# Will this change to a Trainium2 kernel pass its check?

The kernel runs 3 model parts in a row (switch, bloom560, glmedge) on the 8 cores of one Trainium2 chip. It is written with Tile and Bass and kept as a source tree under src/, which a build step joins into one file. The check builds it, runs it in the instruction-level simulator with the race detector on, and compares the outputs with a reference. The source before the change passes.

## The change

~~~diff
--- a/src/bloom560/outproj.py
+++ b/src/bloom560/outproj.py
@@ -20,7 +20,7 @@
     return ticks
 def norm(k, ticks):
     nc, a, pe, v, s, dve, act = k.nc, k.a, k.pe, k.nc.vector, k.nc.scalar, k.dve, k.act
-    warm(k, 3, 5)
+    warm(k, 3, 8)
     for i, (lo, hi) in enumerate(HALVES):
         pe.wait(v, ticks[i])
         last = v.bn_stats(out=a.st2[:, i, :], in_=a.ps[:, lo:hi])
--- a/src/bloom560/sections.py
+++ b/src/bloom560/sections.py
@@ -20,7 +20,7 @@
         k.act.wait(k.nc.scalar, k.act(k.nc.scalar.activation(k.a.y0b[:, 767:768], k.a.zeros[:, 0:1], ACTF.Copy)))
         rest(k, "back")
         load.load_up(k, (2,))
-        warm(k, 4, 4)
+        warm(k, 4, 7)
         ticks = combine.combine(k)
         summed = prepare.bias_sums(k)
         front.norm(k, *ticks)
--- a/src/common/softmax.py
+++ b/src/common/softmax.py
@@ -130,6 +130,7 @@
         self.exp(n - 1)
         self.turn(n - 2)
         self.copy(n - 2)
+        warm(self.k, 1, 2)
         self.turn(n - 1, slice(0, 1))
         self.mix(n - 3)
         self.turn(n - 1, slice(1, 2))
--- a/src/switch/experts.py
+++ b/src/switch/experts.py
@@ -63,17 +63,13 @@
 def expand(k, hid, done):
     nc, a, pe, dve = k.nc, k.a, k.pe, k.dve
     dve.wait(nc.tensor, hid[FT - 1])
-    for (lo, hi), ready, banks in zip(WIDE, (done[:2], done[2:]), ((5, 6), (3, 3))):
+    for (lo, hi), ready, banks in zip(WIDE, (done[:2], done[2:]), ((5, 6), (3, 2))):
         for c, tick in ready:
             c.wait(nc.tensor, tick)
         for h in range(2):
-            out = a.bank(banks[h])[:, (hi - lo) * h * (lo > 0) : (hi - lo) * (h * (lo > 0) + 1)]
+            out = a.bank(banks[h])[:, 0 : hi - lo]
             last = chain(nc, out, ((a.expand[:, s, h, :], a.eo[:, s, lo:hi]) for s in range(2)))
-            if lo == 0:
-                eng, c, copy = (nc.vector, dve, nc.vector.tensor_copy) if h else (nc.scalar, k.act, nc.scalar.copy)
-                pe.wait(eng, pe(last))
-                c(copy(a.back[:, h, lo:hi], out))
-        if lo:
-            pe.wait(nc.scalar, pe(last))
-            k.act(nc.scalar.copy(a.back[:, :, lo:hi], a.bank(3).rearrange("p (h f) -> p h f", h=2)))
+            eng, c, copy = (nc.vector, dve, nc.vector.tensor_copy) if h else (nc.scalar, k.act, nc.scalar.copy)
+            pe.wait(eng, pe(last))
+            c(copy(a.back[:, h, lo:hi], out))
 
--- a/src/switch/sections.py
+++ b/src/switch/sections.py
@@ -135,5 +135,5 @@
         for _ in aside:
             pass
         experts.expand(k, hid, experts.down(k, hid, tail, got_down))
-        warm(k, 2, 12)
+        warm(k, 2, 14)
 
~~~

## Review

The change moves the second-half expand from bank 3 to banks 3 and 2, and alters several warm calls. What does src/switch/experts.py do around expand, and which banks does down use?

~~~text
$ cat -n src/switch/experts.py | sed -n '1,80p'
1	from src.common.columns import six
2	from src.common.kernel import ACTF, ALU, chain
3	from src.switch.config import FT, KT, SLOTS
4	from src.switch.outproj import WIDE
5	def compaction(k):
6	    nc, a, pe = k.nc, k.a, k.pe
7	    ticks = []
8	    for bank, tiles in ((2, (0, 1)), (3, (2, 3)), (4, (4,)), (7, (5,))):
9	        outs = {t: a.bank(bank)[:, 256 * (t % 2) : 256 * (t % 2) + SLOTS] for t in tiles}
10	        for t in tiles:
11	            last = chain(nc, outs[t], ((a.sent_in[:, h, t::KT], a.compact[:, h, 0:SLOTS]) for h in range(2)))
12	        on_act = bank in (2, 4)
13	        eng, c = (nc.scalar, k.act) if on_act else (nc.vector, k.dve)
14	        pe.wait(eng, pe(last))
15	        for t in tiles:
16	            scale = six(a, "switch_g_m", t)
17	            ins = nc.scalar.activation(a.hc[:, t, :], outs[t], ACTF.Copy, scale=scale) if on_act else nc.vector.tensor_scalar_mul(a.hc[:, t, :], outs[t], scale)
18	            ticks.append((c, c(ins)))
19	    return ticks
20	def gate_up(k, ready, aside):
21	    nc, a, pe, dve, v, s = k.nc, k.a, k.pe, k.dve, k.nc.vector, k.nc.scalar
22	    ticks = []
23	    def arriving():
24	        for t, (c, tick) in enumerate(ready):
25	            c.wait(nc.tensor, tick)
26	            yield a.w_e_gate[:, t, 0::FT], a.hc[:, t, :]
27	    for m in range(FT):
28	        out, cols = a.bank((6, 5, 4, 7)[m % 4]), slice(m, None, FT)
29	        if m >= 4:
30	            dve.wait(nc.tensor, ticks[m - 4])
31	        if m:
32	            chain(nc, out[:, 0:SLOTS], ((a.w_e_gate[:, t, cols], a.hc[:, t, :]) for t in range(KT)))
33	        else:
34	            for t, (w, x) in enumerate(arriving()):
35	                nc.tensor.matmul(out[:, 0:SLOTS], w, x, start=t == 0, stop=t == KT - 1)
36	        tick = pe(chain(nc, out[:, 256 : 256 + SLOTS], ((a.w_e_up[:, t, cols], a.hc[:, t, :]) for t in range(KT))))
37	        pe.wait(s, tick)
38	        if m >= 2:
39	            dve.wait(s, ticks[m - 2])
40	        k.act.wait(v, k.act(s.activation(a.relu1[:, m % 2, :], out[:, 0:SLOTS], ACTF.Relu)))
41	        ticks.append(dve(v.tensor_tensor(a.hid1[:, m, 0:SLOTS], a.relu1[:, m % 2, :], out[:, 256 : 256 + SLOTS], op=ALU.mult)))
42	        next(aside, None)
43	    return ticks
44	def down(k, hid, zeros, got):
45	    nc, a, pe = k.nc, k.a, k.pe
46	    k.pool.wait(nc.tensor, zeros)
47	    done = []
48	    for (lo, hi), low, high in zip(WIDE, (2, 3), (4, 7)):
49	        first, second = a.bank(low)[:, 0 : hi - lo], a.bank(high)[:, 0 : hi - lo]
50	        for m in range(FT):
51	            k.dve.wait(nc.tensor, hid[m])
52	            if lo == 0 and m % 4 == 0:
53	                nc.tensor.wait_ge(*got[m // 4])
54	            last = nc.tensor.matmul(first, a.hid1[:, m, 0:128], a.w_e_down[:, m, lo:hi], start=m == 0, stop=m == FT - 1)
55	        pe.wait(nc.scalar, pe(last))
56	        done.append((k.act, k.act(nc.scalar.copy(a.eo[:, 0, lo:hi], first))))
57	        for m in range(FT):
58	            part = second[64 * (m % 2) : 64 * (m % 2) + 64, :]
59	            last = nc.tensor.matmul(part, a.hid1[:, m, 128:192], a.w_e_down[:, m, lo:hi], start=m < 2, stop=m >= FT - 2)
60	        pe.wait(nc.vector, pe(last))
61	        done.append((k.dve, k.dve(nc.vector.tensor_copy(a.eo[:, 1, lo:hi], second))))
62	    return done
63	def expand(k, hid, done):
64	    nc, a, pe, dve = k.nc, k.a, k.pe, k.dve
65	    dve.wait(nc.tensor, hid[FT - 1])
66	    for (lo, hi), ready, banks in zip(WIDE, (done[:2], done[2:]), ((5, 6), (3, 3))):
67	        for c, tick in ready:
68	            c.wait(nc.tensor, tick)
69	        for h in range(2):
70	            out = a.bank(banks[h])[:, (hi - lo) * h * (lo > 0) : (hi - lo) * (h * (lo > 0) + 1)]
71	            last = chain(nc, out, ((a.expand[:, s, h, :], a.eo[:, s, lo:hi]) for s in range(2)))
72	            if lo == 0:
73	                eng, c, copy = (nc.vector, dve, nc.vector.tensor_copy) if h else (nc.scalar, k.act, nc.scalar.copy)
74	                pe.wait(eng, pe(last))
75	                c(copy(a.back[:, h, lo:hi], out))
76	        if lo:
77	            pe.wait(nc.scalar, pe(last))
78	            k.act(nc.scalar.copy(a.back[:, :, lo:hi], a.bank(3).rearrange("p (h f) -> p h f", h=2)))
~~~

Lines 48 to 62 put down's outputs in banks 2, 4, 3, 7; expand waits at lines 67 and 68 for those copies. The old second half of back was copied by the scalar engine alone, now vector copies h=1. Hazards: readers of back that wait on act only, and later or warm users of bank 2. What follows expand in src/switch/sections.py?

~~~text
$ cat -n src/switch/sections.py | sed -n '60,139p'
60	        x.rstd(2)
61	        for i in (6, 7):
62	            x.square(i)
63	        x.rstd(3)
64	        for i in range(4, 8):
65	            x.scale(i)
66	            if i % 2:
67	                x.turn(i // 2)
68	        k.dve.wait(nc.gpsimd, k.dve.n)
69	        ones = k.pool(nc.gpsimd.memset(a.v1[:, :, :, 64:65], 1.0))
70	        late = constants.build(k)
71	        k.pool.wait(nc.gpsimd, k.pool(nc.gpsimd.memset(a.got1a[:], 0.0)))
72	        k.pool.wait(nc.gpsimd, k.pool(nc.gpsimd.memset(a.wo1[64:128, 4:8, :], 0.0)))
73	        prepare.zero(k)
74	        keys = [qkv.keys(k, 0, first_k, on_act=True)]
75	        k.pool.wait(nc.tensor, got_w[qkv.Q])
76	        first_q = qkv.project(k, qkv.Q, 0, x)
77	        for b in range(3):
78	            x.out(1, b)
79	        queries = qkv.queries(k, 0, first_q, on_act=True)
80	        second_k = qkv.project(k, qkv.K, 1, x)
81	        k.pool.wait(nc.tensor, got_w[qkv.V])
82	        qkv.project_v(k, 0, x, range(2))
83	        k.pool.wait(nc.vector, first)
84	        own = qkv.own(k, 0, queries)
85	        keys.append(qkv.keys(k, 1, second_k, on_act=True))
86	        for ticket in got_b:
87	            nc.vector.wait_ge(*ticket)
88	        attention.Attention(k, x, ones, {0: [*keys, (k.dve, own)]}, late).run()
89	def dispatch(k):
90	    a = k.a
91	    with section(
92	        k, "switch_dispatch",
93	        pe="ps ident selg compact xo got1a got1b wo1 sel h1 zeros below mown owner mine ones split blocks nrowb six eight sloperow",
94	        act="ps zeros junk_s rr h1",
95	        dve="ps gown mown rank sel pos16 selg gall mall sums mine owner split nrow nrowb cnt row16 val compact count comb expand h1 rr colv ba2 bx2",
96	    ):
97	        rest(k, "mix1b")
98	        bloom_load.load_qkv(k)
99	        masked = route.masks(k)
100	        outproj.begin(k)
101	        touch(k, pe="wo1", act="sent", dve="h1", bank=6, spare=5)
102	        counted = route.count(k, masked)
103	        outproj.project_own(k, 0)
104	        route.sender(k, counted)
105	        outproj.project_own(k, 1)
106	        route.gated(k)
107	        ready = route.receiver(k)
108	        outproj.select(k, outproj.project_shared(k))
109	        finished(k, k.act, "sent")
110	        finished(k, k.dve, "sent")
111	        warm(k, 6, 2)
112	        rows = columns.turn_rest(k, a.bank(7)[:, 420:])
113	        route.turn(k, ready)
114	        columns.copy_rest(k, a.bank(7)[:, 420:], rows)
115	        warm(k, 6, 6)
116	def expert(k):
117	    nc, a = k.nc, k.a
118	    with section(
119	        k, "switch_experts",
120	        pe="ps sent_in compact hc w_e_gate w_e_up hid1 w_e_down expand eo zeros",
121	        act="ps zeros colv hc relu1 eo back wraw2 wqkv2",
122	        dve="ps colv cnt ncmax flag hc relu1 hid1 eo back alibi2 wqkv2 wext2",
123	        pool="hid1 alibi2",
124	    ):
125	        touch(k, pe="compact", act="hc relu1", dve="hid1", spare=5)
126	        warm(k, 6, 5)
127	        tail = k.pool(nc.gpsimd.memset(a.hid1[:, :, experts.SLOTS :], 0.0))
128	        rest(k, "sent")
129	        got_down = load.load_expert(k, "down")
130	        bloom_load.load_out_projection(k)
131	        bloom_load.load_up(k, (0, 1))
132	        ready = experts.compaction(k)
133	        aside = chain(prepare.alongside(k), route.overflow(k))
134	        hid = experts.gate_up(k, ready, aside)
135	        for _ in aside:
136	            pass
137	        experts.expand(k, hid, experts.down(k, hid, tail, got_down))
138	        warm(k, 2, 12)
~~~

Expand now splits the second copy between scalar and vector. Which lines in src read or place back, and which lines call expand or define warm?

~~~text
$ grep -rnE '\bback\b|warm\(|def bank|\.expand\(' src
src/bloom560/sections.py:21:        rest(k, "back")
src/bloom560/sections.py:23:        warm(k, 4, 4)
src/bloom560/sections.py:40:        warm(k, 3, 6)
src/bloom560/sections.py:60:        warm(k, 2, 4)
src/bloom560/front.py:30:    warm(k, 4, 12)
src/bloom560/outproj.py:23:    warm(k, 3, 5)
src/bloom560/attention.py:12:        self.s, self.p, self.pt, self.nat, self.negm, self.rec, self.back = a.s2, a.p2, a.pt2, a.nat2, a.negm2, a.rec2, a.ident
src/switch/experts.py:75:                c(copy(a.back[:, h, lo:hi], out))
src/switch/experts.py:78:            k.act(nc.scalar.copy(a.back[:, :, lo:hi], a.bank(3).rearrange("p (h f) -> p h f", h=2)))
src/switch/sections.py:23:        warm(k, 3, 12)
src/switch/sections.py:44:        warm(k, 3, 5)
src/switch/sections.py:111:        warm(k, 6, 2)
src/switch/sections.py:115:        warm(k, 6, 6)
src/switch/sections.py:121:        act="ps zeros colv hc relu1 eo back wraw2 wqkv2",
src/switch/sections.py:122:        dve="ps colv cnt ncmax flag hc relu1 hid1 eo back alibi2 wqkv2 wext2",
src/switch/sections.py:126:        warm(k, 6, 5)
src/switch/sections.py:137:        experts.expand(k, hid, experts.down(k, hid, tail, got_down))
src/switch/sections.py:138:        warm(k, 2, 12)
src/switch/plan.py:27:        ("back", [2, 768], BF), ("relu1", [2, SLOTS], F32), end=A0 + 22_016,
src/switch/outproj.py:36:    warm(k, 6, 4)
src/switch/attention.py:12:        self.s, self.p, self.pt, self.nat, self.negm, self.rec, self.back = a.s1, a.p1, a.pt1, a.nat1, a.negm1, a.rec1, a.flip
src/switch/qkv.py:7:def tiles(half, back=False):
src/switch/qkv.py:9:    return (x[:, :, ::-1] if back else x).rearrange("p t (q i) -> p t q i", i=4)
src/switch/qkv.py:33:    nc, out, in_ = k.nc, tiles(k.a.qf1[:, 512 * n : 512 * n + 512], back=True), natural(k.a.bank(6 + n))
src/schedule.py:19:        exchange(k, [(a.back_in[:], a.back[:])], rearrange=ROWS, sizes=dict(j=16))
src/common/warm.py:2:def warm(k, bank, n):
src/common/arena.py:31:    def bank(self, b, n=1, dtype=F32):
src/common/exchange.py:24:            peer, back = (get_cc_xor_peer_info(x, 1, node_id_4=arm.node_id_4) for x in (arm.logical, arm.logical ^ 1))
src/common/exchange.py:28:                cc.wait_inc(sem, engines(back, in_).bit_count(), acquire=[out])
src/common/softmax.py:15:    key = values = s = p = pt = nat = negm = rec = back = None
src/common/softmax.py:37:            warm(k, 2 * (u % 2), 1)
src/common/softmax.py:102:            last = nc.tensor.transpose(turned[:, 128 * u : 128 * u + 128], self.nat[:, u, :], self.back[:])
src/common/softmax.py:137:        warm(self.k, 1, 1)
src/common/softmax.py:144:        warm(self.k, 1, 5)
~~~

Line 138 warms bank 2 directly after expand, and h=1 of the second half now lands in bank 2 with a vector copy after it. This is a hazard: does warm wait for anything, and what addresses does it write?

~~~text
$ cat -n src/common/warm.py | sed -n '1,40p'
1	from src.common.kernel import ACTF
2	def warm(k, bank, n):
3	    out = k.a.bank(bank) if isinstance(bank, int) else bank
4	    for _ in range(n):
5	        k.nc.tensor.matmul(out, k.a.zeros[:, 0:128], k.a.zeros[:], start=True, stop=True)
6	def touch(k, pe="", act="", dve="", bank=7, spare=6):
7	    nc, column = k.nc, k.a.first_column
8	    for name in pe.split():
9	        nc.tensor.matmul(k.a.bank(bank)[0:1, 0:1], column(name), k.a.zeros[:, 0:1], start=True, stop=True)
10	    for names, eng, c, row in ((act, nc.scalar, k.act, 0), (dve, nc.vector, k.dve, 32)):
11	        cells = [column(name) for name in names.split()] + ([] if spare is None else [k.a.bank(spare)[row : row + 1, 0:1]])
12	        for cell in cells:
13	            rows = slice(0, 128) if cell.shape[0] == 128 else slice(row, row + 1)
14	            last = eng.activation(cell, k.a.zeros[rows, 0:1], ACTF.Copy) if eng is nc.scalar else eng.memset(cell, 0.0)
15	        c.wait(eng, c(last))
16	    return k.dve.n
~~~

Line 31 of src/common/arena.py defines bank. What bytes of PSUM does a bank number address?

~~~text
$ cat -n src/common/arena.py | sed -n '1,60p'
1	from concourse import mybir
2	BF, F32, I32 = mybir.dt.bfloat16, mybir.dt.float32, mybir.dt.int32
3	SIZE = {BF: 2, F32: 4, I32: 4}
4	BYTES = 210_944
5	W0 = 0
6	WU2, WO2, WQ2 = 65_536, 131_072, 147_456
7	A0 = 158_208
8	C0 = 206_848
9	def nbytes(free, dtype):
10	    n = SIZE[dtype]
11	    for x in free:
12	        n *= x
13	    return n
14	class Arena:
15	    def __init__(self, tc, *plans):
16	        nc = tc.nc
17	        nc.alloc_sbuf_tensor("arena", [128, BYTES], mybir.dt.uint8)
18	        base = nc.sbuf_base - BYTES
19	        self.plan = {}
20	        for plan in plans:
21	            for name, (offset, free, dtype) in plan.items():
22	                assert name not in self.plan and offset % 32 == 0 and offset + nbytes(free, dtype) <= BYTES, name
23	                self.plan[name] = (offset, free, dtype)
24	                setattr(self, name, nc.alloc_sbuf_tensor_at(name, [128, *free], dtype, offset=base + offset))
25	        self.ps = nc.alloc_psum_tensor("ps", [128, 4096], F32)
26	    def first_column(self, name):
27	        column = getattr(self, name)[:]
28	        while len(column.shape) > 2:
29	            column = column[:, 0]
30	        return column[:, 0:1]
31	    def bank(self, b, n=1, dtype=F32):
32	        view = self.ps[:, 512 * b : 512 * (b + n)]
33	        return view if dtype == F32 else view.bitcast(dtype)
34	def stack(base, *items, end=BYTES):
35	    plan, at = {}, base
36	    for name, free, dtype in items:
37	        plan[name] = (at, free, dtype)
38	        at += -(-nbytes(free, dtype) // 32) * 32
39	    assert at <= end, (items[-1][0], at, end)
40	    return plan
~~~

The WIDE ranges set which bytes of bank 2 the vector copy reads. Where in src are WIDE and HALVES set, and to which values?

~~~text
$ grep -rnE '^(WIDE|HALVES)|def (section|touch|chain|rest|finished)\b|class ' src
src/bloom560/outproj.py:6:HALVES = ((0, 512), (512, 1024))
src/bloom560/attention.py:3:class Attention(Units):
src/bloom560/qkv.py:5:class Projection:
src/switch/front.py:12:class Tokens:
src/switch/outproj.py:6:WIDE = ((0, 512), (512, 768))
src/switch/attention.py:4:class Attention(Units):
src/common/warm.py:6:def touch(k, pe="", act="", dve="", bank=7, spare=6):
src/common/arena.py:14:class Arena:
src/common/stream.py:2:class Stream:
src/common/stream.py:28:def rest(k, name):
src/common/order.py:2:class Counter:
src/common/order.py:16:def finished(k, counter, *names, before=0):
src/common/order.py:19:def section(k, name, **uses):
src/common/exchange.py:14:class Relay:
src/common/exchange.py:78:class Rows:
src/common/exchange.py:101:class Blocks:
src/common/softmax.py:14:class Units:
src/common/kernel.py:8:class Kernel:
src/common/kernel.py:23:def chain(nc, out, pairs):
src/build.py:43:class Module:
src/build.py:112:            self.edit(n.lineno, line.index(n.name.encode(), line.index(b"class " if isinstance(n, ast.ClassDef) else b"def ", n.col_offset) + 4), n.name, self.prefix + n.name)
src/glmedge/mlp.py:7:class Fold:
~~~

The change also adds a warm call in src/common/softmax.py with bank 1 between copy and turn. Which accesses to bank 1 surround it, and what orders them?

~~~text
$ cat -n src/common/softmax.py | sed -n '14,93p'
14	class Units:
15	    key = values = s = p = pt = nat = negm = rec = back = None
16	    units = on_dve = ()
17	    fill = ()
18	    def __init__(self, k):
19	        self.k, self.t, self.last = k, {}, len(self.units) - 1
20	    def wait(self, engine, *key):
21	        counter, tick = self.t[key]
22	        counter.wait(engine, tick)
23	    def place(self, u):
24	        return self.units[u][1] % 4
25	    def mixed(self, u):
26	        return (6 + u // 4 % 2 if u < self.last else 7 - u // 4 % 2), self.place(u)
27	    def halves(self, u):
28	        n = self.units[u][2] // 128
29	        mid = (n + 1) // 2 if u == self.last else n
30	        return [(i, lo, hi, bank) for i, lo, hi, bank in ((0, 0, mid, 4 + u % 2), (1, mid, n, 0)) if lo < hi]
31	    def score(self, u):
32	        k, nc, (head, tile, n) = self.k, self.k.nc, self.units[u]
33	        if u >= 2:
34	            self.wait(nc.tensor, "max", u - 2)
35	        out = k.a.bank(2 * (u % 2), 2)
36	        if u in self.fill:
37	            warm(k, 2 * (u % 2), 1)
38	        for x in range(0, n, 512):
39	            last = nc.tensor.matmul(out[:, x : min(n, x + 512)], self.q(head, tile), self.key[:, x : min(n, x + 512)], start=True, stop=True)
40	        self.t["score", u] = k.pe, k.pe(last)
41	    def maximum(self, u):
42	        k, v, (head, tile, n) = self.k, self.k.nc.vector, self.units[u]
43	        self.wait(v, "score", u)
44	        if u >= 2:
45	            self.wait(v, "exp", u - 2, 0)
46	        self.t["max", u] = k.dve, k.dve(v.tensor_tensor_reduce(
47	            out=self.s[:, u % 2, 0:n], in0=k.a.bank(2 * (u % 2), 2)[:, 0:n], in1=self.bias(head, tile, n), scale=-1.0, scalar=3.0e38,
48	            op0=ALU.add, op1=ALU.min, accum_out=self.negm[:, u : u + 1],
49	        ))
50	    def exp(self, u):
51	        k, s = self.k, self.k.nc.scalar
52	        self.wait(s, "max", u)
53	        if u >= 2:
54	            self.wait(s, "turn", u - 2, 0)
55	        for i, lo, hi, _ in self.halves(u):
56	            x = slice(128 * lo, 128 * hi)
57	            self.t["exp", u, i] = k.act, k.act(s.activation(self.p[:, u % 2, x], self.s[:, u % 2, x], ACTF.Exp, bias=self.negm[:, u : u + 1], scale=-1.0))
58	    def turn(self, u, only=slice(None)):
59	        k, nc = self.k, self.k.nc
60	        for i, lo, hi, bank in self.halves(u)[only]:
61	            self.wait(nc.tensor, "exp", u, i)
62	            if u >= 2:
63	                self.wait(nc.tensor, *(("max", u - 1) if i else ("copy", u - 2, 0)))
64	            for j in range(lo, hi):
65	                last = nc.tensor.transpose(k.a.bank(bank, dtype=BF)[:, 128 * (j - lo) : 128 * (j - lo) + 128], self.weights(self.p[:, u % 2, :], j), k.a.ident[:])
66	            self.t["turn", u, i] = k.pe, k.pe(last)
67	    def copy(self, u):
68	        k, nc = self.k, self.k.nc
69	        on_dve = u in self.on_dve or u == self.last
70	        eng, c, copy = (nc.vector, k.dve, nc.vector.tensor_copy) if on_dve else (nc.scalar, k.act, nc.scalar.copy)
71	        for i, lo, hi, bank in self.halves(u):
72	            self.wait(eng, "turn", u, i)
73	            if u >= 2 and not i:
74	                self.wait(eng, "mix", u - 2)
75	            self.t["copy", u, i] = c, c(copy(self.pt[:, u % 2, 128 * lo : 128 * hi], k.a.bank(bank, dtype=BF)[:, 0 : 128 * (hi - lo)]))
76	    def mix(self, u):
77	        k, nc, (bank, place), taken = self.k, self.k.nc, self.mixed(u), COLUMNS[self.units[u][0]]
78	        if u % 4 == 0 and u >= 8:
79	            self.wait(nc.tensor, "sent", u - 8)
80	        if u == self.last:
81	            self.wait(nc.tensor, "sent", u - 7)
82	        out, v, n = k.a.bank(bank)[:, 128 * place : 128 * place + 65], self.values[:].rearrange("p j h e -> p j (h e)"), self.units[u][2] // 128
83	        for i, lo, hi, _ in self.halves(u):
84	            self.wait(nc.tensor, "copy", u, i)
85	            for j in range(lo, hi):
86	                last = nc.tensor.matmul(out, self.pt[:, u % 2, 128 * j : 128 * j + 128], v[:, j, taken], start=j == 0, stop=j == n - 1)
87	        self.t["mix", u] = k.pe, k.pe(last)
88	    def places(self, first, n):
89	        lo = min(self.mixed(u)[1] for u in range(first, first + n))
90	        return slice(lo, lo + n)
91	    def normalize(self, first, n):
92	        k, v, at = self.k, self.k.nc.vector, self.places(first, n)
93	        out = k.a.bank(self.mixed(first)[0]).rearrange("p (u e) -> p u e", u=4)[:, at, :]
~~~

Warm carries no wait and writes the whole 512 columns of its bank. Does section, or wait and finished in src/common/order.py, place any wait that could order line 138 behind the vector copy?

~~~text
$ cat -n src/common/order.py | sed -n '1,60p'
1	from contextlib import contextmanager
2	class Counter:
3	    def __init__(self, tc, name, engine):
4	        self.sem, self.engine, self.n = tc.alloc_semaphore(name), engine, 0
5	        self.seen = {}
6	    def __call__(self, ins, by=1):
7	        ins.then_inc(self.sem, by)
8	        self.n += by
9	        return self.n
10	    def wait(self, engine, tick):
11	        if tick > self.seen.get(engine, 0):
12	            engine.wait_ge(self.sem, tick)
13	            self.seen[engine] = tick
14	    def reset(self):
15	        self.n, self.seen = 0, {}
16	def finished(k, counter, *names, before=0):
17	    k.early.setdefault((counter.sem, counter.n - before), []).extend(getattr(k.a, x)[:] for x in names)
18	@contextmanager
19	def section(k, name, **uses):
20	    counters = dict(pe=k.pe, act=k.act, dve=k.dve, pool=k.pool)
21	    for c in counters.values():
22	        c.reset()
23	    k.stream.reset()
24	    k.early, done = {}, {}
25	    with k.tc.tile_critical(name=name, done=done):
26	        yield
27	        for which, names in uses.items():
28	            c = counters[which]
29	            assert c.n, (name, which)
30	            done.setdefault((c.sem, c.n), []).extend(getattr(k.a, x)[:] for x in names.split())
31	        for key, tensors in (*k.early.items(), *k.stream.done.items()):
32	            done.setdefault(key, []).extend(tensors)
~~~

The helper chain and the counters decide whether any wait sits between line 71 of src/switch/experts.py and warm. What does src/common/kernel.py do in chain and in Kernel?

~~~text
$ cat -n src/common/kernel.py | sed -n '1,50p'
1	import concourse.bass as bass
2	from concourse import mybir
3	from src.common.arena import I32
4	from src.common.order import Counter
5	from src.common.stream import Stream
6	ALU, ACTF, AX = mybir.AluOpType, mybir.ActivationFunctionType, mybir.AxisListType
7	CORES = [list(range(8))]
8	class Kernel:
9	    def __init__(self, tc, ins, outs, arena):
10	        self.tc, self.nc, self.ins, self.outs, self.a = tc, tc.nc, ins, outs, arena
11	        nc = self.nc
12	        self.stream = Stream(tc)
13	        self.bunch = tc.alloc_semaphore("bunch")
14	        self.pool, self.pe = Counter(tc, "pool", nc.gpsimd), Counter(tc, "pe", nc.tensor)
15	        self.act, self.dve = Counter(tc, "act", nc.scalar), Counter(tc, "dve", nc.vector)
16	    def load_index(self):
17	        return self.stream.load(self.a.index, self.a.index[0:1, 0:1], self.nc.partition_id_tensor[0:1, 0:1].bitcast(I32))
18	    def find(self, engine, ticket):
19	        engine.wait_ge(*ticket)
20	        return engine.value_load(self.a.index[0:1, 0:1], min_val=0, max_val=7)
21	def src(ap, offset, *dims):
22	    return bass.AP(ap, offset, [list(d) for d in dims])
23	def chain(nc, out, pairs):
24	    pairs = list(pairs)
25	    for i, (lhsT, rhs) in enumerate(pairs):
26	        last = nc.tensor.matmul(out, lhsT, rhs, start=i == 0, stop=i == len(pairs) - 1)
27	    return last
~~~

The new softmax warm in bank 1 is safe or unsafe by the parity of the last unit. What do the units of the switch attention look like?

~~~text
$ cat -n src/switch/attention.py | sed -n '1,60p'
1	from src.common.order import finished
2	from src.common.softmax import Units, spread
3	from src.switch import qkv
4	class Attention(Units):
5	    units = [(0, i, 1024) for i in range(8)] + [(1, i, 1024) for i in range(4)]
6	    on_dve = (1, 3, 5, 7, 9)
7	    def __init__(self, k, tokens, ones, ready, late):
8	        super().__init__(k)
9	        self.late, self.v1 = late, {}
10	        a = k.a
11	        self.key, self.values = a.k1, a.v1
12	        self.s, self.p, self.pt, self.nat, self.negm, self.rec, self.back = a.s1, a.p1, a.pt1, a.nat1, a.negm1, a.rec1, a.flip
13	        self.tokens, self.ones, self.ready = tokens, ones, ready
14	    def v(self, n):
15	        self.v1[n] = qkv.values(self.k, n, qkv.project_v(self.k, n, self.tokens, range(0 if n else 2, 4)), self.ones)
16	    def second_q(self):
17	        k = self.k
18	        tick = qkv.queries(k, 1, qkv.project(k, qkv.Q, 1, self.tokens), on_act=False)
19	        self.ready[4] = [(k.dve, qkv.own(k, 1, tick))]
20	    def shared_q(self):
21	        self.ready[8] = [(self.k.dve, qkv.shared(self.k))]
22	    def score(self, u):
23	        for counter, tick in self.ready.get(u, ()):
24	            counter.wait(self.k.nc.tensor, tick)
25	        super().score(u)
26	    def turn(self, u, *only):
27	        if u < 2:
28	            self.k.act.wait(self.k.nc.tensor, self.v1[u])
29	        super().turn(u, *only)
30	    def mix(self, u):
31	        if u == 0:
32	            self.k.act.wait(self.k.nc.tensor, self.v1[1])
33	        super().mix(u)
34	    def send(self, first, n, on_act=False):
35	        k = self.k
36	        k.pool.wait(k.nc.tensor, self.late)
37	        super().send(first, n, on_act)
38	        if first == 4:
39	            finished(k, k.act, "mix1a")
40	            finished(k, k.dve, "mix1a")
41	    def q(self, head, tile):
42	        return (self.k.a.qb1 if head else self.k.a.qa1)[:, 128 * tile : 128 * tile + 128]
43	    def bias(self, head, tile, n):
44	        table, at = (self.k.a.bias_b, 128 * (3 - tile)) if head else (self.k.a.bias_a, 128 * (7 - tile))
45	        return table[:, at : at + n]
46	    def weights(self, p, j):
47	        return p[:, 512 * (j // 4) + j % 4 : 512 * (j // 4) + 512 : 4]
48	    def sent(self, g, i, n, turned, on_act):
49	        a = self.k.a
50	        return spread(a.mix1a[0:64, :, 64 * g : 64 * g + 64] if g < 2 else a.mix1b[64:128, :, :], i, n, turned)
51	    def run(self):
52	        super().run({
53	            (1, "score"): lambda: self.v(0), (2, "score"): lambda: self.v(1), (3, "score"): self.second_q, (6, "mix"): self.shared_q,
54	        })
~~~

The same softmax code serves the bloom attention. What are its units?

~~~text
$ cat -n src/bloom560/attention.py | sed -n '1,60p'
1	from src.bloom560.qkv import K, Q, TURNED, V, Projection
2	from src.common.softmax import Units, spread
3	class Attention(Units):
4	    order = [(0, range(0, 4)), (1, range(0, 4)), (0, range(4, 8)), (1, range(7, 3, -1))]
5	    units = [(h, i, 128 * i + 128) for h, tiles in order for i in tiles]
6	    on_dve = (1, 3, 5, 7, 9, 13)
7	    fill = range(10, 16)
8	    def __init__(self, k, projections):
9	        super().__init__(k)
10	        a, self.projections = k.a, projections
11	        self.key, self.values = a.k2, a.v2
12	        self.s, self.p, self.pt, self.nat, self.negm, self.rec, self.back = a.s2, a.p2, a.pt2, a.nat2, a.negm2, a.rec2, a.ident
13	    def wait_for(self, c, *what):
14	        for m in what:
15	            for counter, tick in self.projections[c].ticks[m]:
16	                counter.wait(self.k.nc.tensor, tick)
17	    def score(self, u):
18	        if u % 8 == 0:
19	            self.wait_for(u // 8, Q, K)
20	        if u == 9:
21	            self.wait_for(1, TURNED)
22	        super().score(u)
23	    def turn(self, u, *only):
24	        if u == 1:
25	            self.wait_for(0, V)
26	        super().turn(u, *only)
27	    def mix(self, u):
28	        if u % 8 == 0:
29	            self.wait_for(u // 8, TURNED)
30	        super().mix(u)
31	    def q(self, head, tile):
32	        return (self.k.a.qb2 if head else self.k.a.qa2)[:, 128 * tile : 128 * tile + 128]
33	    def bias(self, head, tile, n):
34	        return self.k.a.alibi2[:, head, 1024 - n : 1024]
35	    def weights(self, p, j):
36	        return p[:, 128 * j : 128 * j + 128]
37	    def sent(self, g, i, n, turned, on_act):
38	        return spread(self.k.a.mix2[64 * (g % 2) : 64 * (g % 2) + 64, :, 64 * (g // 2) : 64 * (g // 2) + 64], i, n, turned)
39	def attention(k):
40	    one, two = Projection(k, 0, (1, 0, 5, 7)), Projection(k, 1, (1, 3, 3, 3))
41	    for m in (K, Q, V):
42	        one.project(m, 0)
43	    for m in (K, Q, V):
44	        one.project(m, 1)
45	        one.take(m)
46	    Attention(k, (one, two)).run({
47	        (1, "turn"): one.turn, (2, "score"): lambda: two.project(K, 0),
48	        (3, "score"): lambda: (two.project(K, 1), two.take(K)),
49	        (3, "mix"): lambda: two.project(Q, 0, one.ticks[Q]),
50	        (4, "turn"): lambda: two.project(Q, 1), (5, "score"): lambda: two.take(Q),
51	        (5, "turn"): lambda: two.project(V, 0, two.ticks[K]),
52	        (6, "turn"): lambda: two.project(V, 1), (7, "score"): lambda: two.take(V),
53	        (8, "score"): two.turn,
54	    })
~~~

Tensor waits for nothing between the last expand matmul and warm, so that overwrite is open. Both attentions end at an odd last unit (11 and 15), so the softmax warm follows maximum n-2.

## Verdict

1. The change puts the second-half expand result h=1 in bank 2 instead of bank 3 and copies it on vector; the closing warm stays in bank 2 (src/switch/sections.py line 138), now 14 matmuls.
2. Overwrite by expand, closed: down's copy out of bank 2 is done[0] (experts.py lines 55 and 56), awaited on tensor at lines 67 and 68.
3. Writers of back, closed: both engines list back in the section (lines 121 and 122), and order.py line 30 takes the final counts.
4. Softmax warm in bank 1, closed for the scores: the last units are 11 and 15, so banks 0 and 1 hold unit n-2. turn(n-2) waits exp(n-2), which waits maximum(n-2) (softmax.py lines 52 and 61). turn(n-1, 1) writes bank 0 later.
5. Main risk, fires: warm writes all 512 columns of bank 2 and has no wait (warm.py lines 2 to 5). Vector copies columns 0 to 255 of bank 2 after the last expand matmul, and tensor waits for nothing before warm. Formerly the last copy read bank 3, and bank 2's last reader was awaited. Now the vector read and tensor write are unordered: data race.

Forecast: data race.

## The check

~~~text
tile_stack_switch_bloom560_glmedge.py: 40 modules, 1953 lines
E   concourse.bass_interp.WorkerRaceCondition: Worker process crashed during simulation: 1 (exit code 1), 2 (exit code 1), 3 (exit code 1), 4 (exit code 1), 5 (exit code 1), 6 (exit code 1), 7 (exit code 1), 8 (exit code 1)
E   Worker 1 raised bass_rust.PsumBankConflict: PSUM bank conflict (core 0): DVE READ(ps) and the earlier PE WRITE(ps) both use PSUM bank 2, partitions 0-31, and nothing orders them: the earlier instruction is PE instruction #675 and engine DVE is only synchronized with PE instructions through #673. Two engines may not access one 2048-byte PSUM bank within the same 32-partition quadrant at the same time, reads included and whether or not their bytes overlap (here partitions 0-127 on PE and 0-127 on DVE): the bank is one single-ported RAM per partition and the hardware does not arbitrate. On trn2 the NEFF runs to completion and NRT reports TRAINIUM_NC_ERROR_TYPE_PSUM_COLLISION (NRT_EXEC_COMPLETED_WITH_ERR, code 1004), a colliding read can return corrupted data and a colliding Activation or DVE write is mostly dropped; measured for every pairing of a PE write, an Activation read or write and a DVE read or write in one block, clean across quadrants and across banks. Order the two with a semaphore wait, or put them on different banks. (neuron-cc's scheduler fences such pairs, in a pass c
E   Prior Instruction I-1664 :  PE Matmult out=[dt.float32@ps_set+1024:[[4096, 128], [1, 512]]] in=[dt.bfloat16@timed_kernel/zeros_104_set:[[512, 128], [1, 512]], dt.bfloat16@timed_kernel/zeros_104_set:[[512, 128], [1, 128]]] start_tensor_calc=True stop_tensor_calc=True tile_size=(128, 128) tile_position=(0, 0)  layer=timed_kernel
E   Current Instruction I-1662 : DVE TensorCopy wait:S[pe]>=89 out=[dt.bfloat16@timed_kernel/back_145_set+1280:[[1536, 128], [1, 256]]] in=[dt.float32@ps_set+1024:[[4096, 128], [1, 256]]]  update:S[dve]++1 layer=timed_kernel
E   Prior WRITE AP: PhysicalAccessPattern(ap=[[4096, 128], [1, 512]], offset=1024, dtype=dt.float32, dynamic_ap_info=None, memref='ps', memsetref='ps_set', shape_register=None, bass_ap=None)
E   Current READ AP: PhysicalAccessPattern(ap=[[4096, 128], [1, 256]], offset=1024, dtype=dt.float32, dynamic_ap_info=None, memref='ps', memsetref='ps_set', shape_register=None, bass_ap=None)
E   Prior Instruction Traceback:
E     File "test_sim_stack_switch_bloom560_glmedge.py", line 1161, in test_tile_stack_switch_bloom560_glmedge
E       _rtest()
E     File "test_sim_stack_switch_bloom560_glmedge.py", line 867, in test_tile_stack_switch_bloom560_glmedge
E       _ret = tile_stack_switch_bloom560_glmedge_kernel(tc, ins, outs)
E     File "src/main.py:32, in tile_stack_switch_bloom560_glmedge_kernel
E       schedule__run(k)
E     File "src/schedule.py:18, in schedule__run
E       switch_sections__expert(k)
E     File "src/switch/sections.py:138, in switch_sections__expert
E       common_warm__warm(k, 2, 14)
E     File "src/common/warm.py:5, in common_warm__warm
E       k.nc.tensor.matmul(out, k.a.zeros[:, 0:128], k.a.zeros[:], start=True, stop=True)
E   Current Instruction Traceback:
E     File "test_sim_stack_switch_bloom560_glmedge.py", line 1161, in test_tile_stack_switch_bloom560_glmedge
E       _rtest()
E     File "test_sim_stack_switch_bloom560_glmedge.py", line 867, in test_tile_stack_switch_bloom560_glmedge
E       _ret = tile_stack_switch_bloom560_glmedge_kernel(tc, ins, outs)
E     File "src/main.py:32, in tile_stack_switch_bloom560_glmedge_kernel
E       schedule__run(k)
E     File "src/schedule.py:18, in schedule__run
E       switch_sections__expert(k)
E     File "src/switch/sections.py:137, in switch_sections__expert
E       switch_experts__expand(k, hid, switch_experts__down(k, hid, tail, got_down))
E     File "src/switch/experts.py:74, in switch_experts__expand
E       c(copy(a.back[:, h, lo:hi], out))
E   (The other workers' errors are in this exception's `raised`, and on stderr.)
1 failed
~~~

## Finding the cause

The run reported a PsumBankConflict in bank 2 between the warm at src/switch/sections.py line 138 and the copy at src/switch/experts.py line 74. Bank 4 was last read by done[1], which expand awaits on tensor before its first half. Does the kernel pass with the warm in bank 4?

The message names PE instruction 675, a Matmult of warm, and the DVE TensorCopy I-1662 in PSUM bank 2. The changed banks tuple ((5, 6), (3, 2)) in expand of src/switch/experts.py puts the second-half h=1 result in bank 2, and vector copies its 256 columns into back at line 74 once pe reaches 89. src/switch/sections.py line 138 then issues 14 matmuls of 512 columns into bank 2, and warm (src/common/warm.py lines 2 to 5) waits for nothing. Before the change bank 2 had no reader after done[0], which tensor had awaited. Bank 4 is free there: its last reader in down is the vector copy done[1], awaited on tensor at the head of expand's first half, and expand writes banks 5, 6, 3 and 2.

~~~diff
--- a/src/switch/sections.py
+++ b/src/switch/sections.py
@@ -135,5 +135,5 @@
         for _ in aside:
             pass
         experts.expand(k, hid, experts.down(k, hid, tail, got_down))
-        warm(k, 2, 14)
+        warm(k, 4, 14)
 
~~~

The bank 2 conflict should disappear, since the closing warm writes bank 4, whose copy by vector is awaited before expand's first matmul. The whole kernel likely passes; the combine code beside the bank 4 warm of the bloom section was not opened and carries the remaining doubt.

~~~text
tile_stack_switch_bloom560_glmedge.py: 40 modules, 1953 lines
Relative error of output 0 in the simulator: 4.141e-03
Relative error of output 1 in the simulator: 6.899e-03
Relative error of output 2 in the simulator: 7.873e-03
1 passed
~~~

## Why

The change made expand in src/switch/experts.py put the second-half h=1 result into PSUM bank 2, from which vector copies 256 columns into back at line 74. The warm at src/switch/sections.py line 138 then writes all 512 columns of bank 2 on tensor, with no wait for that copy. The run reported PsumBankConflict there, with DVE synchronized with PE through #673 and the warm matmul at #675. Moving only this warm to bank 4, with its 14 matmuls and the rest of the change kept, made the check pass; tensor had awaited bank 4's copy, done[1]. In these runs the closing warm failed in a bank whose copy tensor had not awaited, and held in one whose last copy out tensor had awaited: bank 2 before the change, bank 4 after the repair.

Read before the verdict: src/switch/experts.py:1-80, src/switch/sections.py:60-139, src/common/warm.py:1-40, src/common/arena.py:1-60, src/common/softmax.py:14-93, src/common/order.py:1-60, src/common/kernel.py:1-50, src/switch/attention.py:1-60, src/bloom560/attention.py:1-60.
